# Will this change to a Trainium2 kernel pass its check?

The kernel runs 3 model parts in a row (gte, moonl, ernie) on the 8 cores of one Trainium2 chip. It is written with Tile and Bass and kept as a source tree under src/, which a build step joins into one file. The check builds it, runs it in the instruction-level simulator with the race detector on, and compares the outputs with a reference. The source before the change passes.

## The change

~~~diff
--- a/src/ernie/mlp.py
+++ b/src/ernie/mlp.py
@@ -14,6 +14,8 @@
             for t in range(8):
                 last = pe.matmul(out[:, f], w[:, t, f * 128 : f * 128 + 128], e.h2A[:, t, :], start=t == 0, stop=t == 7)
         last.then_inc(s.ep, 1)
+def pe_down(k):
+    pe, e, s = k.nc.tensor, k.e, k.s
     pe.wait_ge(s.eh, 2)
     y = k.bank.f32(7, 192).rearrange("p (t n) -> p t n", t=8)
     for m in range(8):
@@ -24,6 +26,8 @@
     act, e, s = k.nc.scalar, k.e, k.s
     act.wait_ge(s.ep, GATE)
     act.activation(e.eact[:], k.bank.f32(4, 72), ACT.Silu).then_inc(s.eh, 1)
+def act_part(k):
+    act, e, s = k.nc.scalar, k.e, k.s
     act.wait_ge(s.ep, DOWN)
     act.copy(e.epart[:], k.bank.f32(7, 192)).then_inc(s.ed, 1)
 def dve(k):
--- a/src/moonl/first.py
+++ b/src/moonl/first.py
@@ -70,7 +70,7 @@
         k.fill(1)
     last.then_inc(s.fd, 1)
     keys.pe(k, keys.REST)
-    k.fill(20)
+    k.fill(28)
     side.pe_rows(k)
 def act(k):
     act, m, s = k.nc.scalar, k.m, k.s
--- a/src/schedule.py
+++ b/src/schedule.py
@@ -83,8 +83,8 @@
     m_first.pool(k)
     e_oproj.pool(k)
     m_mlp.pool(k, (0, 1, 2))
+    m_rows.pool(k)
     e_mlp.pool(k)
-    m_rows.pool(k)
     m_rows.pool_done(k)
     for sem, sends in ((s.s_mpart, 3), (s.s_f2, 4), (s.sent, 17)):
         nc.gpsimd.wait_ge(sem, sends * SENT)
@@ -120,6 +120,7 @@
     e_oproj.pe(k)
     e_mlp.pe(k)
     m_rows.pe(k)
+    e_mlp.pe_down(k)
     e_mlp.finish_pe(k)
 def act(k):
     consts.act_loads(k)
@@ -146,6 +147,7 @@
     m_mlp.act_parts(k, (0, 1, 2))
     e_mlp.act(k)
     m_rows.act(k)
+    e_mlp.act_part(k)
     e_mlp.finish_act(k)
 def dve(k):
     k.pid_dve = k.nc.vector.partition_id()
@@ -175,11 +177,11 @@
     e_oproj.dve_rows(k)
     m_mlp.dve_own(k)
     e_oproj.dve_all(k)
-    e_mlp.dve(k)
     m_mlp.dve_sum(k)
     m_mlp.dve_last(k)
+    e_mlp.dve(k)
+    m_rows.dve(k)
     e_mlp.dve_part(k)
-    m_rows.dve(k)
     m_rows.dve_land(k)
     e_mlp.finish_dve(k)
 def run(tc, ins, outs):
~~~

## Review

The change splits pe_down and act_part out of src/ernie/mlp.py and reorders the calls in src/schedule.py. This look asks how the second part of src/schedule.py orders the pool, pe, act and dve stages around m_rows and e_mlp.

~~~text
$ cat -n src/schedule.py | sed -n '81,160p'
81	    m_attn.pool(k)
82	    m_oproj.pool(k)
83	    m_first.pool(k)
84	    e_oproj.pool(k)
85	    m_mlp.pool(k, (0, 1, 2))
86	    e_mlp.pool(k)
87	    m_rows.pool(k)
88	    m_rows.pool_done(k)
89	    for sem, sends in ((s.s_mpart, 3), (s.s_f2, 4), (s.sent, 17)):
90	        nc.gpsimd.wait_ge(sem, sends * SENT)
91	def pe(k):
92	    k.pid_pe = k.nc.tensor.partition_id()
93	    k.nc.tensor.wait_ge(k.s.ones, 1)
94	    warm.keep(k, 6, 7)
95	    g_turn.pe(k, (0, 1, 2))
96	    g_turn.pe_biases(k)
97	    g_turn.pe_tables(k)
98	    g_qkv.pe(k, 0)
99	    g_turn.pe(k, (3, 4))
100	    g_qkv.pe(k, 1)
101	    g_qkv.pe(k, 2)
102	    g_qkv.pe_values(k)
103	    g_attn.pe(k, k.ga)
104	    g_turn.pe_own(k)
105	    params.pe(k)
106	    g_oproj.pe(k)
107	    g_mlp.pe(k)
108	    m_inp.pe(k)
109	    m_proj.pe(k)
110	    g_rows.pe(k)
111	    g_side.pe_down(k)
112	    e_keys.pe(k, e_keys.EARLY)
113	    m_lift.pe(k)
114	    m_attn.pe(k, k.ma)
115	    m_oproj.pe(k)
116	    k.fill.give(m_mlp.steps(k))
117	    m_first.pe(k)
118	    e_qkv.pe(k)
119	    e_attn.pe(k)
120	    e_oproj.pe(k)
121	    e_mlp.pe(k)
122	    m_rows.pe(k)
123	    e_mlp.finish_pe(k)
124	def act(k):
125	    consts.act_loads(k)
126	    k.nc.scalar.preload_act_table_set("natural_log_exp_and_others")
127	    g_turn.act(k)
128	    g_qkv.act(k)
129	    attention.act(k, k.ga)
130	    g_turn.act_own(k)
131	    g_oproj.act(k)
132	    g_mlp.act(k)
133	    m_inp.act(k)
134	    m_proj.act(k)
135	    g_side.act_parts(k)
136	    e_keys.act(k, e_keys.EARLY)
137	    m_lift.act(k)
138	    attention.act(k, k.ma)
139	    m_oproj.act(k)
140	    m_first.act(k)
141	    e_qkv.act(k)
142	    m_mlp.act_up(k, (0,))
143	    e_attn.act(k)
144	    m_mlp.act_up(k, (1, 2))
145	    e_oproj.act(k)
146	    m_mlp.act_parts(k, (0, 1, 2))
147	    e_mlp.act(k)
148	    m_rows.act(k)
149	    e_mlp.finish_act(k)
150	def dve(k):
151	    k.pid_dve = k.nc.vector.partition_id()
152	    g_turn.dve(k)
153	    g_qkv.dve(k)
154	    attention.dve(k, k.ga)
155	    params.dve(k)
156	    g_oproj.dve(k)
157	    g_mlp.dve(k)
158	    m_inp.dve(k)
159	    g_side.dve_hidden(k)
160	    m_proj.dve(k)
~~~

The schedule lines show pool calling e_mlp before m_rows (lines 86 and 87), with line 90 waiting for sent at 17 sends. This look asks what src/moonl/rows.py waits on, increments and writes on each engine.

~~~text
$ cat -n src/moonl/rows.py | sed -n '1,80p'
1	from src.common import exchange
2	from src.common.exchange import FIRST_GOT
3	from src.moonl.mlp import P0
4	def landing(k, r):
5	    return k.m.land1[64 * (r // 4) : 64 * (r // 4) + 64, r % 4, :]
6	def half(k, x):
7	    return k.bank.bf(2 + x, 512, rows=(0, 64))
8	def pe(k):
9	    pe, m, s = k.nc.tensor, k.m, k.s
10	    pe.wait_ge(s.pt, P0 + 3)
11	    pe.wait_ge(s.y1, 1)
12	    for x in range(2):
13	        for t in range(4):
14	            last = pe.transpose(half(k, x)[:, t * 128 : t * 128 + 128], m.y1T[:, 4 * x + t, :], k.c.id[:])
15	        last.then_inc(s.rwp, 1)
16	def act(k):
17	    k.nc.scalar.wait_ge(k.s.rwp, 4)
18	    k.nc.scalar.copy(k.m.mrows[:, 512:1024], half(k, 1)).then_inc(k.s.rwa, 1)
19	def dve(k):
20	    k.nc.vector.wait_ge(k.s.rwp, 3)
21	    k.nc.vector.tensor_copy(k.m.mrows[:, 0:512], half(k, 0)).then_inc(k.s.rw, 1)
22	def dve_land(k):
23	    dve, m, s = k.nc.vector, k.m, k.s
24	    dve.wait_ge(s.rw, 4)
25	    dve.wait_ge(s.rwa, 1)
26	    dve.tensor_copy(landing(k, 0), m.mrows[:]).then_inc(s.rw, 1)
27	def pool(k):
28	    k.nc.gpsimd.wait_ge(k.s.rw, 4)
29	    k.nc.gpsimd.wait_ge(k.s.rwa, 1)
30	    exchange.to_first(k, [landing(k, r) for r in range(8)], k.m.mrows[:], k.s.l1)
31	def pool_done(k):
32	    pool, s = k.nc.gpsimd, k.s
33	    pool.wait_ge(s.rw, 5)
34	    pool.wait_ge(s.l1, FIRST_GOT)
35	    pool.sem_inc(s.done1, 1)
~~~

The schedule shows k.fill.give at line 116 ahead of m_first.pe at line 117, the stage whose fill count the change raises from 20 to 28. This look asks what m_first does around that fill and on the other engines.

~~~text
$ cat -n src/moonl/first.py | sed -n '1,80p'
1	from src.common import exchange
2	from src.common.consts import col
3	from src.common.exchange import GOT
4	from src.common.isa import ALU, BF, F32, cast, spread
5	from src.common.norms import TABLES, rms_act, rms_pe
6	from src.common.stream import landed
7	from src.ernie import keys
8	from src.gte import side
9	from src.moonl.config import CFG, FIRST, HIDDEN
10	from src.moonl.inp import x
11	SLOT = (1, 0, 2, 3)
12	OWN = SLOT.index(0)
13	N = 8 * FIRST
14	COLS = len(SLOT) * FIRST
15	def normed(k):
16	    return k.m.hF[:, :, 0 : N // 2].bitcast(BF).rearrange("p b (t n) -> p b t n", t=8)
17	def residual(k):
18	    return k.m.hF[:, :, N // 2 : N // 2 + N]
19	def down(k):
20	    return k.bank.f32(6, 8 * COLS).rearrange("p (m b n) -> p b m n", m=8, b=len(SLOT))
21	def columns(ap):
22	    return ap.rearrange("p (t n) -> p t n", t=8)
23	def own(k):
24	    return columns(residual(k)[:, OWN])
25	def dve_residual(k, out):
26	    dve = k.nc.vector
27	    for a, b in ((0, 6), (6, 8)):
28	        dve.tensor_tensor(own(k)[:, a:b], out[:, a:b, 0:FIRST], x(k, a, b - 1)[:, :, 0:FIRST], op=ALU.add).then_inc(k.s.fx, 1)
29	def act_norm(k):
30	    act, m, s = k.nc.scalar, k.m, k.s
31	    act.wait_ge(s.fx, 2)
32	    rms_act(k, 2, 1, own(k), columns(m.fsq[:]), m.frs[:], k.bank.f32(6, FIRST), 8, k.c.eps[:, 1:2])
33	def pe_squares(k):
34	    rms_pe(k, 2, 1, columns(k.m.fsq[:]), k.bank.f32(6, FIRST), range(8))
35	def dve_norm(k):
36	    dve, m, s = k.nc.vector, k.m, k.s
37	    dve.wait_ge(s.fx, 2)
38	    dve.tensor_tensor(columns(m.fxg[:]), own(k), cast(col(k, "moonl_g_m"), FIRST), op=ALU.mult).then_inc(s.ng, 1)
39	    dve.wait_ge(s.ng, 4)
40	    dve.wait_ge(s.nr, 4)
41	    dve.tensor_tensor(normed(k)[:, OWN], columns(m.fxg[:]), spread(m.frs[:], 1, 8), op=ALU.mult).then_inc(s.fh, 1)
42	def pool_send(k):
43	    m, s = k.m, k.s
44	    k.nc.gpsimd.wait_ge(s.fh, 1)
45	    exchange.to_die(k, [(x, m.hF[:, SLOT.index(x)], m.hF[:, OWN], s.xf1) for x in range(1, 4)], s.sent)
46	def pool_clear(k):
47	    k.nc.gpsimd.wait_ge(k.s.op, 1)
48	    k.nc.gpsimd.memset(k.m.mwd[:, 5], 0.0).then_inc(k.s.mz, 1)
49	    k.nc.gpsimd.memset(k.m.land1[:].bitcast(F32), 0.0).then_inc(k.s.mz, 1)
50	def pe(k):
51	    pe, m, s = k.nc.tensor, k.m, k.s
52	    for name in ("mwg", "mwu", "mwd"):
53	        landed(k, pe, name)
54	    pe.wait_ge(s.fh, 1)
55	    pe.wait_ge(s.xf1, 3 * GOT)
56	    for w, b in ((m.mwg, 4), (m.mwu, 5)):
57	        if b == 5:
58	            keys.copied(k, pe, keys.LAST[-1])
59	        out = k.bank.f32(b, len(HIDDEN) * COLS).rearrange("p (f b n) -> p f b n", f=len(HIDDEN), b=len(SLOT))
60	        for f, first in enumerate(HIDDEN):
61	            for t in range(8):
62	                last = pe.matmul(out[:, f], w[:, t, first : first + 128], normed(k)[:, :, t, :], start=t == 0, stop=t == 7)
63	        last.then_inc(s.fg, 1)
64	    side.pe_squares(k)
65	    pe.wait_ge(s.fa, 2)
66	    out = k.bank.f32(6, 8 * COLS).rearrange("p (m c) -> p m c", m=8)
67	    for f in range(len(HIDDEN)):
68	        for i in range(8):
69	            last = pe.matmul(out[:, i], m.mwd[:, f, i * 128 : i * 128 + 128], m.fhid[:, f, :], start=f == 0 and i == 0, stop=f == len(HIDDEN) - 1 and i == 7)
70	        k.fill(1)
71	    last.then_inc(s.fd, 1)
72	    keys.pe(k, keys.REST)
73	    k.fill(20)
74	    side.pe_rows(k)
75	def act(k):
76	    act, m, s = k.nc.scalar, k.m, k.s
77	    keys.act(k, keys.LAST)
78	    act.preload_act_table(CFG.FUNC)
79	    side.act_squares(k)
80	    act.wait_ge(s.fg, 1)
~~~

The schedule shows m_mlp.steps being given to the fill at line 116 of src/schedule.py. This look asks what those steps of src/moonl/mlp.py wait on and increment, and what its dve_sum, dve_last and pool parts do.

~~~text
$ cat -n src/moonl/mlp.py | sed -n '1,80p'
1	from src.common import exchange, mlp, norms
2	from src.common.exchange import GOT
3	from src.common.isa import ALU
4	from src.moonl.config import CFG
5	G0, D0, P0, U0 = 4, 5, 4, 6
6	def steps(k):
7	    pe, m, s = k.nc.tensor, k.m, k.s
8	    pe.wait_ge(s.no, norms.H2)
9	    pe.wait_ge(s.xx2, 3 * GOT)
10	    for g in range(len(CFG.GROUPS)):
11	        yield from mlp.up_steps(k, CFG, m.h2[:], m.mwg, m.mwu, g, G0)
12	    yield from mlp.down_steps(k, CFG, m.mhid, m.mwd, G0)
13	def act_up(k, groups, back=True):
14	    k.nc.scalar.preload_act_table(CFG.FUNC)
15	    for g in groups:
16	        mlp.up_act(k, CFG, k.m.mact, g, G0)
17	    if back:
18	        k.nc.scalar.preload_act_table_set(norms.TABLES)
19	def act_parts(k, runs):
20	    for j in runs:
21	        mlp.part_act(k, CFG, k.m.mpart, j, D0)
22	def dve_up(k, groups):
23	    for g in groups:
24	        mlp.up_dve(k, CFG, k.m.mact, k.m.mhid, g, G0)
25	def dve_own(k):
26	    mlp.own_dve(k, CFG, k.m.x2[:].rearrange("p t n -> p (t n)"), k.m.mu[:], D0)
27	def dve_sum(k):
28	    m, s = k.m, k.s
29	    mlp.sum_dve(k, CFG, m.mu[:], m.mrecv, m.mu[:], (s.xp2_1, s.xp2_2, s.xp2_3), U0 + 1)
30	def dve_last(k):
31	    dve, m, s = k.nc.vector, k.m, k.s
32	    x = CFG.ORDER[2]
33	    dve.wait_ge(s.su, U0 + 3)
34	    dve.wait_ge((s.xp2_1, s.xp2_2, s.xp2_3)[x - 1], GOT)
35	    dve.tensor_tensor(m.y1T[:].rearrange("p t n -> p (t n)"), m.mu[:], m.mrecv[:, x - 1], op=ALU.add).then_inc(s.y1, 1)
36	def pool(k, runs):
37	    m, s = k.m, k.s
38	    for j in runs:
39	        x = CFG.ORDER[j]
40	        k.nc.gpsimd.wait_ge(s.pt, P0 + j + 1)
41	        exchange.to_die(k, [(x, m.mrecv[:, x - 1], m.mpart[:, x - 1], (s.xp2_1, s.xp2_2, s.xp2_3)[x - 1])], s.s_mpart)
~~~

The steps in src/moonl/mlp.py call up_steps and down_steps of src/common/mlp.py, imported at its line 1. This look asks how many steps they yield and which waits, banks and increments each step holds.

~~~text
$ cat -n src/common/mlp.py | sed -n '1,80p'
1	from src.common.isa import ALU
2	SLOTS = 4
3	def bank(k, cfg, b, j):
4	    n = SLOTS * cfg.TOK
5	    return k.bank.f32(b, n, at=j * n)
6	def whole(k, cfg, b, g):
7	    return k.bank.f32(b, len(cfg.GROUPS[g]) * SLOTS * cfg.TOK)
8	def out(k, cfg, slot):
9	    return k.bank.f32(cfg.DOWN + slot, cfg.KT * cfg.TOK)
10	def up_steps(k, cfg, xp, wg, wu, g, g0):
11	    pe, s = k.nc.tensor, k.s
12	    if g >= 2:
13	        pe.wait_ge(s.hd, g0 + g - 1)
14	    for w, b, sem in ((wg, g % 2, s.gt), (wu, 2 + g % 2, s.up)):
15	        for j, f in enumerate(cfg.GROUPS[g]):
16	            first = cfg.TILES[f]
17	            dst = bank(k, cfg, b, j).rearrange("p (s n) -> p s n", s=SLOTS)
18	            for t in range(cfg.KT):
19	                last = pe.matmul(dst, w[:, t, first : first + 128], xp[:, :, t, :], start=t == 0, stop=t == cfg.KT - 1)
20	                if t == cfg.KT - 1 and f == cfg.GROUPS[g][-1]:
21	                    last.then_inc(sem, 1)
22	                yield
23	def up_act(k, cfg, buf, g, g0):
24	    act, s = k.nc.scalar, k.s
25	    src = whole(k, cfg, g % 2, g)
26	    act.wait_ge(s.gt, g0 + g + 1)
27	    if g >= 2:
28	        act.wait_ge(s.hd, g0 + g - 1)
29	    act.activation(buf[:, g % 2, : src.shape[1]], src, cfg.FUNC).then_inc(s.ga, 1)
30	def up_dve(k, cfg, buf, hid, g, g0):
31	    dve, s = k.nc.vector, k.s
32	    src, tiles = whole(k, cfg, 2 + g % 2, g), cfg.GROUPS[g]
33	    dve.wait_ge(s.up, g0 + g + 1)
34	    dve.wait_ge(s.ga, g0 + g + 1)
35	    dst = hid[:, tiles[0] : tiles[-1] + 1, :].rearrange("p m n -> p (m n)")
36	    dve.tensor_tensor(dst, buf[:, g % 2, : src.shape[1]], src, op=ALU.mult).then_inc(s.hd, 1)
37	def down_steps(k, cfg, hid, wd, g0):
38	    pe, s = k.nc.tensor, k.s
39	    for slot in cfg.ORDER:
40	        ps = out(k, cfg, slot)
41	        for g, tiles in enumerate(cfg.GROUPS):
42	            if slot == cfg.ORDER[0]:
43	                pe.wait_ge(s.hd, g0 + (max(g + 1, len(cfg.GROUPS) - 1) if cfg.DOWN < 4 else g + 1))
44	            for f in tiles:
45	                for m in range(cfg.KT):
46	                    last = pe.matmul(ps[:, m * cfg.TOK : (m + 1) * cfg.TOK], wd[:, f, m * 128 : (m + 1) * 128], hid[:, f, slot * cfg.TOK : (slot + 1) * cfg.TOK],
47	                                     start=f == 0 and m == 0, stop=f == len(cfg.TILES) - 1 and m == cfg.KT - 1)
48	                    if f == len(cfg.TILES) - 1 and m == cfg.KT - 1:
49	                        last.then_inc(s.dn, 1)
50	                    yield
51	def part_act(k, cfg, part, j, d0):
52	    act, s = k.nc.scalar, k.s
53	    x = cfg.ORDER[j]
54	    act.wait_ge(s.dn, d0 + j + 1)
55	    act.copy(part[:, x - 1], out(k, cfg, x)).then_inc(s.pt, 1)
56	def own_dve(k, cfg, x, u, d0):
57	    k.nc.vector.wait_ge(k.s.dn, d0 + SLOTS)
58	    k.nc.vector.tensor_tensor(u, x, out(k, cfg, 0), op=ALU.add).then_inc(k.s.su, 1)
59	def sum_dve(k, cfg, x, recv, u, arrived, u0):
60	    dve, s = k.nc.vector, k.s
61	    for j in range(2):
62	        slot = cfg.ORDER[j]
63	        dve.wait_ge(arrived[slot - 1], 16)
64	        if u0 + j:
65	            dve.wait_ge(s.su, u0 + j)
66	        dve.tensor_tensor(u, u if j else x, recv[:, slot - 1], op=ALU.add).then_inc(s.su, 1)
~~~

The up steps per group depend on GROUPS and KT of the moonl CFG, and the number of fill calls at line 70 of src/moonl/first.py on HIDDEN, imported at its line 9. This look asks for their values in src/moonl/config.py.

~~~text
$ grep -rnE . src/moonl/config.py
1:from types import SimpleNamespace
2:from src.common.isa import ACT
3:KT, TOK = 8, 64
4:HIDDEN = [128 * f for f in range(5)] + [576]
5:GROUPS = [(0, 1), (2, 3), (4, 5)]
6:FIRST = 3
7:FUNC = ACT.Silu
8:SCALE = 0.132680694
9:BLOCKS = 4
10:CFG = SimpleNamespace(KT=KT, TOK=TOK, TILES=HIDDEN, GROUPS=GROUPS, FUNC=FUNC, DOWN=0, ORDER=(1, 3, 2, 0))
~~~

The moonl config gives 32 steps per group, so with six steps at line 70 the old fill ends at 26 and the new at 34, which enters bank 1 earlier, at index g % 2 of line 14 in src/common/mlp.py. This look asks which bank side.pe_rows and the other side stages use.

~~~text
$ cat -n src/gte/side.py | sed -n '1,80p'
1	from src.common import exchange, norms
2	from src.common.consts import col
3	from src.common.exchange import GOT
4	from src.common.isa import ALU
5	from src.ernie import keys
6	from src.gte.config import CFG, HIDDEN, SIDE
7	COLS = 4 * SIDE
8	RUN, PART, SUMS = 5, 4, 3
9	def hidden(k, bank):
10	    return k.bank.f32(bank, len(HIDDEN) * COLS)
11	def down(k):
12	    return k.bank.f32(0, 6 * COLS).rearrange("p (m x n) -> p x m n", m=6, x=4)
13	def first_half(k, w, bank, sem):
14	    out = hidden(k, bank).rearrange("p (f x n) -> p f x n", f=len(HIDDEN), x=4)
15	    for f, first in enumerate(HIDDEN):
16	        for t in range(6):
17	            last = k.nc.tensor.matmul(out[:, f], w[:, t, first : first + 128], k.g.x1S[:, :, t, :], start=t == 0, stop=t == 5)
18	    last.then_inc(sem, 1)
19	def pe_gate(k):
20	    k.nc.tensor.wait_ge(k.s.no, norms.X1S)
21	    k.nc.tensor.wait_ge(k.s.xs1, 3 * GOT)
22	    first_half(k, k.g.wg, 2, k.s.gt)
23	def pe_up(k):
24	    first_half(k, k.g.wu, 3, k.s.up)
25	def act_gate(k):
26	    k.nc.scalar.wait_ge(k.s.gt, len(CFG.GROUPS) + 1)
27	    k.nc.scalar.activation(k.g.actS[:], hidden(k, 2), CFG.FUNC).then_inc(k.s.ga, 1)
28	def dve_hidden(k):
29	    dve, g, s = k.nc.vector, k.g, k.s
30	    dve.wait_ge(s.up, len(CFG.GROUPS) + 1)
31	    dve.wait_ge(s.ga, len(CFG.GROUPS) + 1)
32	    dve.tensor_tensor(g.hidS[:].rearrange("p f n -> p (f n)"), g.actS[:], hidden(k, 3), op=ALU.mult).then_inc(s.hd, 1)
33	def pe_down(k):
34	    pe, g, s = k.nc.tensor, k.g, k.s
35	    pe.wait_ge(s.hd, len(CFG.GROUPS) + 1)
36	    out = k.bank.f32(0, 6 * COLS).rearrange("p (m c) -> p m c", m=6)
37	    for m in range(6):
38	        for f in range(6):
39	            last = pe.matmul(out[:, m], g.wd[:, f, m * 128 : m * 128 + 128], g.hidS[:, f, :], start=f == 0, stop=f == 5)
40	    last.then_inc(s.dn, 1)
41	def act_parts(k):
42	    act, g, s = k.nc.scalar, k.g, k.s
43	    act.wait_ge(s.dn, RUN)
44	    act.copy(g.partS[:].rearrange("p x (m n) -> p x m n", m=6), down(k)[:, 1:4])
45	    act.copy(g.ownS[:], down(k)[:, 0]).then_inc(s.pt, 1)
46	def pool_parts(k):
47	    g, s = k.g, k.s
48	    k.nc.gpsimd.wait_ge(s.pt, PART)
49	    exchange.to_die(k, [(x, g.psumS[:, x - 1], g.partS[:, x - 1], s.xps) for x in range(1, 4)], s.sent)
50	def received(k):
51	    return k.g.psumS[:].rearrange("p x (t n) -> p x t n", t=6)
52	def pool_sum(k):
53	    pool, g, s = k.nc.gpsimd, k.g, k.s
54	    pool.wait_ge(s.no, norms.X1F)
55	    pool.wait_ge(s.xps, 3 * GOT)
56	    for j, more in enumerate((g.ownS[:], received(k)[:, 0], received(k)[:, 1])):
57	        if j:
58	            pool.wait_ge(s.su, SUMS + j)
59	        pool.tensor_tensor(g.x1F[:], g.x1F[:], more, op=ALU.add).then_inc(s.su, 1)
60	def dve_total(k):
61	    k.nc.vector.wait_ge(k.s.su, SUMS + 3)
62	    norms.ln_dve_sum(k, k.g.x1F[:], received(k)[:, 2], k.g.zbS[:], k.g.zS[:])
63	def sums(k):
64	    return k.bank.f32(6, SIDE, at=256), k.bank.f32(1, SIDE, at=256)
65	def pe_mean(k):
66	    norms.ln_pe_mean(k, [(k.s.zb, 3, k.g.zbS[:])], sums(k)[0])
67	def dve_center(k):
68	    norms.ln_dve_center(k, 2, 3, k.g.zS[:], k.g.cS[:], sums(k)[0])
69	def act_squares(k):
70	    norms.ln_act_squares(k, 2, k.g.cS[:], k.g.sqS[:])
71	def pool_gain(k):
72	    norms.ln_pool(k, 2, 3, k.g.cS[:], k.g.xgS[:], col(k, "gte_g_m"))
73	def pe_squares(k):
74	    norms.ln_pe_squares(k, 2, 3, k.g.sqS[:], sums(k)[1])
75	def act_rstd(k):
76	    norms.ln_act_rstd(k, 2, 3, 768, k.g.rsS[:], sums(k)[1], k.c.eps[:, 0:1])
77	def dve_out(k):
78	    norms.ln_dve_out(k, 2, 3, k.g.cS[:], k.g.xgS[:], k.g.rsS[:], col(k, "gte_b_m"), ((k.g.y0S[:], slice(0, SIDE)),))
79	def turned(k):
80	    return k.bank.bf(3, 768, rows=(0, SIDE))
~~~

The fill at line 73 of src/moonl/first.py stands right behind keys.pe with REST, so steps 27 to 34 follow that stage more closely. This look asks which banks src/ernie/keys.py uses and who copies them out.

~~~text
$ cat -n src/ernie/keys.py | sed -n '1,80p'
1	from src.common.stream import landed
2	GROUPS = [list(range(g, min(g + 4, 66))) for g in range(0, 66, 4)]
3	EARLY, LATE, LAST, REST = range(8), range(8, 12), range(12, 16), range(16, len(GROUPS))
4	BANKS = {EARLY: (4, 5, 6, 7), LATE: (2, 3, 4, 7), LAST: (2, 3, 7, 5), REST: (4,)}
5	ON_DVE = (0, 2, 4, 6, 9, 11, 13, 15)
6	ON_ACT = tuple(g for g in range(len(GROUPS)) if g not in ON_DVE)
7	HALF = 8
8	def where(g):
9	    part = next(x for x in BANKS if g in x)
10	    banks, i = BANKS[part], g - part[0]
11	    return banks[i % len(banks)], g - len(banks) if i >= len(banks) else None
12	def bank(k, g):
13	    return k.bank.f32(where(g)[0], 128 * len(GROUPS[g]))
14	def gates(gate, s, n):
15	    return [gate(sem, sum(g < n for g in groups)) for sem, groups in ((s.kev_d, ON_DVE), (s.kev_a, ON_ACT))]
16	def copied(k, engine, g):
17	    for sem, groups in ((k.s.kev_d, ON_DVE), (k.s.kev_a, ON_ACT)):
18	        if g in groups:
19	            engine.wait_ge(sem, groups.index(g) + 1)
20	def pe(k, part):
21	    pe, e, s = k.nc.tensor, k.e, k.s
22	    for g in part:
23	        if g == EARLY[0]:
24	            landed(k, pe, "kc")
25	            pe.wait_ge(s.lx, 1)
26	            pe.wait_ge(s.lz, 1)
27	            pe.wait_ge(s.rw, 1)
28	        if g == HALF:
29	            landed(k, pe, "kc2")
30	        copied(k, pe, where(g)[1])
31	        for x, n in enumerate(GROUPS[g]):
32	            last = pe.matmul(bank(k, g)[:, 128 * x : 128 * x + 128], e.kc[:, n // 11, n % 11, :], k.c.id[:], start=True, stop=True)
33	        last.then_inc(s.kp, 1)
34	def take(k, engine, copy, sem, groups, part):
35	    for g in part:
36	        if g in groups:
37	            engine.wait_ge(k.s.kp, g + 1)
38	            first = GROUPS[g][0]
39	            copy(k.e.kT[:, first : first + len(GROUPS[g])].rearrange("p t n -> p (t n)"), bank(k, g)).then_inc(sem, 1)
40	def act(k, part):
41	    take(k, k.nc.scalar, k.nc.scalar.copy, k.s.kev_a, ON_ACT, part)
42	def dve(k, part):
43	    take(k, k.nc.vector, k.nc.vector.tensor_copy, k.s.kev_d, ON_DVE, part)
~~~

The old fill of src/moonl/first.py ended inside bank 2 of group 0, whereas the new one passes to bank 1. This look asks what the rest of that file does on ACT, DVE and Pool, including reads of banks.

~~~text
$ cat -n src/moonl/first.py | sed -n '75,140p'
75	def act(k):
76	    act, m, s = k.nc.scalar, k.m, k.s
77	    keys.act(k, keys.LAST)
78	    act.preload_act_table(CFG.FUNC)
79	    side.act_squares(k)
80	    act.wait_ge(s.fg, 1)
81	    act.activation(m.fact[:], k.bank.f32(4, len(HIDDEN) * COLS), CFG.FUNC).then_inc(s.fa, 1)
82	    act.preload_act_table_set(TABLES)
83	    side.act_rstd(k)
84	    keys.act(k, keys.REST)
85	def dve(k):
86	    dve, m, s = k.nc.vector, k.m, k.s
87	    dve.wait_ge(s.fg, 2)
88	    dve.wait_ge(s.fa, 1)
89	    dve.tensor_tensor(m.fhid[:].rearrange("p f c -> p (f c)"), m.fact[:], k.bank.f32(5, len(HIDDEN) * COLS), op=ALU.mult).then_inc(s.fa, 1)
90	    dve.wait_ge(s.fd, 1)
91	    dve.tensor_copy(m.fpart[:].rearrange("p b (m n) -> p b m n", m=8), down(k)).then_inc(s.fp, 1)
92	    for j, x in enumerate((0, 1)):
93	        b = SLOT.index(x)
94	        dve.tensor_tensor(columns(m.fu[:, j]), columns(residual(k)[:, b]), down(k)[:, b], op=ALU.add).then_inc(s.fs, 1)
95	    flat = lambda ap: ap.rearrange("p j n -> p (j n)")
96	    side.dve_out(k)
97	    for x in range(1, 4):
98	        dve.wait_ge(s.fs, x + 1)
99	        dve.wait_ge((s.xp3_1, s.xp3_2, s.xp3_3)[x - 1], 2 * GOT if x == 3 else GOT)
100	        out = k.e.x6[:].rearrange("p j t n -> p (j t n)") if x == 3 else flat(m.fu[:])
101	        dve.tensor_tensor(out, flat(m.fu[:]), flat(m.frecv[:, x - 1]), op=ALU.add).then_inc(s.y3 if x == 3 else s.fs, 1)
102	def pool(k):
103	    m, s = k.m, k.s
104	    k.nc.gpsimd.wait_ge(s.fp, 1)
105	    two, three = SLOT.index(2), SLOT.index(3)
106	    exchange.to_die(k, [(1, m.frecv[:, 0], m.fpart[:, 0:2], s.xp3_1), (2, m.frecv[:, 1], m.fpart[:, two : three + 1], s.xp3_2),
107	                        (3, m.frecv[:, 2, 0], m.fpart[:, three], s.xp3_3), (3, m.frecv[:, 2, 1], m.fpart[:, two], s.xp3_3)], s.s_f2)
108	    side.pool_rows(k)
~~~

Line 64 of src/gte/side.py puts sums in bank 1 at column 256, and act_rstd reads it with no wait by PE before step 33; steps 33 and 34 write columns 0 to 255. This look asks how docs treat engines touching the same bank.

~~~text
$ grep -rnE 'zero.?region|pending.?zero|whole bank|same bank|start=True|2 ?KB bank|bank collision|PSUM bank' docs
(library or docs, not printed)
~~~

docs/trainium-docs/memories/02-psum.md line 11 names an error when PE writes and ACT or DVE reads one bank and quadrant at once. This look asks how docs say the simulator or detector treats such a pair.

~~~text
$ grep -rnE '([Cc]ollision|[Rr]ace detector|race check|detect_race).*|PSUM.*simulator|simulator.*PSUM' docs/trainium-docs/memories/02-psum.md
(library or docs, not printed)
~~~

Line 206 of docs/trainium-docs/memories/02-psum.md says unordered accesses of two engines to one bank and quadrant are reported whatever their bytes. The side.py view stopped at line 80, with pe_rows, dve_rows and pool_rows unseen. This look asks what side.pe_rows waits on, since it ordered the old first step in bank 1.

~~~text
$ cat -n src/gte/side.py | sed -n '79,100p'
79	def turned(k):
80	    return k.bank.bf(3, 768, rows=(0, SIDE))
81	def pe_rows(k):
82	    pe, s = k.nc.tensor, k.s
83	    pe.wait_ge(s.kev_a, len(keys.ON_ACT))
84	    pe.wait_ge(s.kev_d, len(keys.ON_DVE))
85	    pe.wait_ge(s.no, norms.Y0S)
86	    for t in range(6):
87	        last = pe.transpose(turned(k)[:, t * 128 : t * 128 + 128], k.g.y0S[:, t, :], k.c.id[:])
88	    last.then_inc(s.rwp, 1)
89	def dve_rows(k):
90	    dve, g, s = k.nc.vector, k.g, k.s
91	    dve.wait_ge(s.rwp, 2)
92	    dve.tensor_copy(g.rows[64:80], turned(k)).then_inc(s.rw, 1)
93	    dve.wait_ge(s.rw, 2)
94	    dve.tensor_copy(g.land0[:, 0, :], g.rows[:]).then_inc(s.rw, 1)
95	def pool_rows(k):
96	    k.nc.gpsimd.wait_ge(k.s.rw, 2)
97	    exchange.to_first(k, [k.g.land0[64:80, r, :] for r in range(8)], k.g.rows[64:80], k.s.l0)
~~~

Line 85 of src/gte/side.py shows that side.pe_rows waits for no at Y0S, which follows the read of bank 1; the new fill reaches bank 1 ahead of it. The moved ernie and moonl stages show no cycle in the lines read. Does the check report the bank 1 pair?

## Verdict

1. The change splits pe_down and act_part behind m_rows, reorders DVE and Pool, and raises the fill at src/moonl/first.py:73 from 20 to 28.
2. Reorder, waits: m_rows.pe needs pt and y1; dve_last precedes e_mlp.dve, m_rows.dve precedes dve_part, and Pool needs rw 4. No cycle follows.
3. Reorder, banks: the transposes use banks 2 and 3, Down bank 7.
4. Fill: each group has 2 x 2 x 8 = 32 steps. Old steps by line 73: 6 + 20 = 26, in bank 2. New: 6 + 28 = 34, so steps 33 and 34 write bank 1 (g % 2, src/common/mlp.py:14).
5. Bank 1 also holds side sums at column 256 (src/gte/side.py:64), read by ACT in side.act_rstd at src/moonl/first.py:83. Formerly side.pe_rows waited for no at Y0S before bank 1 was entered. Now no wait of PE in the lines read before step 33 follows that read: the ACT part of fa 2 precedes it, and keys REST has no copied wait. Columns 0 to 255 differ from 256, but the documented detector rule is by bank and quadrant. This weighs most: a data race.

Forecast: data race.

## The check

~~~text
tile_stack_gte_moonl_ernie.py: 46 modules, 2116 lines
E   concourse.bass_interp.WorkerRaceCondition: Worker process crashed during simulation: 1 (exit code 1), 2 (exit code 1), 3 (exit code 1), 4 (exit code 1), 5 (exit code 1), 6 (exit code 1), 7 (exit code 1), 8 (exit code 1)
E   Worker 1 raised bass_rust.PsumBankConflict: PSUM bank conflict (core 0): PE WRITE(banks) and the earlier Activation READ(banks) both use PSUM bank 1, partitions 0-31, and nothing orders them: the earlier instruction is Activation instruction #110 and engine PE is only synchronized with Activation instructions through #109. Two engines may not access one 2048-byte PSUM bank within the same 32-partition quadrant at the same time, reads included and whether or not their bytes overlap (here partitions 0-127 on Activation and 0-127 on PE): the bank is one single-ported RAM per partition and the hardware does not arbitrate. On trn2 the NEFF runs to completion and NRT reports TRAINIUM_NC_ERROR_TYPE_PSUM_COLLISION (NRT_EXEC_COMPLETED_WITH_ERR, code 1004), a colliding read can return corrupted data and a colliding Activation or DVE write is mostly dropped; measured for every pairing of a PE write, an Activation read or write and a DVE read or write in one block, clean across quadrants and across banks. Order the two with a semaphore wait, or put them on different banks. (neuron-cc's sched
E   Prior Instruction I-10197 : ACT Activation wait:S[ns]>=9 out=[dt.float32@timed_kernel/rsS_170_set:[[16, 128], [1, 16]]] in=[dt.float32@banks_set+768:[[4096, 128], [1, 16]], dt.float32@timed_kernel/eps_108_set:[[2, 128], [1, 1]], 0.0013020833333333333, 0] func=ActivationFunctionType.Ln  update:S[nl]++1 layer=timed_kernel
E   Current Instruction I-9256 :  PE Matmult out=[dt.float32@banks_set+512:[[4096, 128], [1, 256]]] in=[dt.bfloat16@timed_kernel/h2_215_set:[[2048, 128], [512, 4], [1, 64]], dt.bfloat16@timed_kernel/mwg_179_set+256:[[5632, 128], [1, 128]]] start_tensor_calc=True stop_tensor_calc=False tile_size=(128, 128) tile_position=(0, 0)  layer=timed_kernel
E   Prior READ AP: PhysicalAccessPattern(ap=[[4096, 128], [1, 16]], offset=768, dtype=dt.float32, dynamic_ap_info=None, memref='banks', memsetref='banks_set', shape_register=None, bass_ap=None)
E   Current WRITE AP: PhysicalAccessPattern(ap=[[4096, 128], [1, 256]], offset=512, dtype=dt.float32, dynamic_ap_info=None, memref='banks', memsetref='banks_set', shape_register=None, bass_ap=None)
E   Prior Instruction Traceback:
E     File "test_sim_stack_gte_moonl_ernie.py", line 1161, in test_tile_stack_gte_moonl_ernie
E       _rtest()
E     File "test_sim_stack_gte_moonl_ernie.py", line 867, in test_tile_stack_gte_moonl_ernie
E       _ret = tile_stack_gte_moonl_ernie_kernel(tc, ins, outs)
E     File "src/main.py:6, in tile_stack_gte_moonl_ernie_kernel
E       schedule__run(tc, ins, outs)
E     File "src/schedule.py:198, in schedule__run
E       program(k)
E     File "src/schedule.py:141, in schedule__act
E       moonl_first__act(k)
E     File "src/moonl/first.py:83, in moonl_first__act
E       gte_side__act_rstd(k)
E     File "src/gte/side.py:76, in gte_side__act_rstd
E       common_norms__ln_act_rstd(k, 2, 3, 768, k.g.rsS[:], gte_side__sums(k)[1], k.c.eps[:, 0:1])
E     File "src/common/norms.py:27, in common_norms__ln_act_rstd
E       common_norms__act_rstd(k, out, count, eps, ln + rms, rs)
E     File "src/common/norms.py:11, in common_norms__act_rstd
E       act.activation(rs, total, common_isa__ACT.Ln, bias=eps, scale=1.0 / count).then_inc(s.nl, 1)
E   Current Instruction Traceback:
E     File "test_sim_stack_gte_moonl_ernie.py", line 1161, in test_tile_stack_gte_moonl_ernie
E       _rtest()
E     File "test_sim_stack_gte_moonl_ernie.py", line 867, in test_tile_stack_gte_moonl_ernie
E       _ret = tile_stack_gte_moonl_ernie_kernel(tc, ins, outs)
E     File "src/main.py:6, in tile_stack_gte_moonl_ernie_kernel
E       schedule__run(tc, ins, outs)
E     File "src/schedule.py:198, in schedule__run
E       program(k)
E     File "src/schedule.py:117, in schedule__pe
E       moonl_first__pe(k)
E     File "src/moonl/first.py:73, in moonl_first__pe
E       k.fill(28)
E     File "src/common/fill.py:14, in __call__
E       self.taken += next(self.steps, self) is not self
...
E       yield from common_mlp__up_steps(k, moonl_config__CFG, m.h2[:], m.mwg, m.mwu, g, moonl_mlp__G0)
E     File "src/common/mlp.py:19, in common_mlp__up_steps
E       last = pe.matmul(dst, w[:, t, first : first + 128], xp[:, :, t, :], start=t == 0, stop=t == cfg.KT - 1)
E   (The other workers' errors are in this exception's `raised`, and on stderr.)
1 failed
~~~

## Finding the cause

The run answers yes: the PE write at src/common/mlp.py:19 and the ACT Ln read at src/common/norms.py:11 meet unordered in bank 1. This look asks which lines increment or wait on nl and nr, to see which count marks that Ln, and who else increments ef.

~~~text
$ grep -rnE 's\.(nl|nr|ef)\b' src
src/gte/mlp.py:17:    pe.wait_ge(s.nr, 1)
src/ernie/mlp.py:41:    dve.tensor_copy(e.parts[:, 0, :], e.epart[:]).then_inc(s.ef, 1)
src/ernie/mlp.py:57:    pe.wait_ge(s.ef, 2)
src/ernie/qkv.py:38:    dve.wait_ge(s.nr, 7)
src/ernie/oproj.py:49:    dve.tensor_copy(e.x2A[:, 0, :], e.ex2[:].rearrange("p t n -> p (t n)")).then_inc(s.ef, 1)
src/ernie/oproj.py:51:    dve.wait_ge(s.nr, 8)
src/moonl/first.py:40:    dve.wait_ge(s.nr, 4)
src/common/norms.py:11:    act.activation(rs, total, ACT.Ln, bias=eps, scale=1.0 / count).then_inc(s.nl, 1)
src/common/norms.py:12:    act.wait_ge(s.nl, n + 1)
src/common/norms.py:13:    act.activation(rs, rs, ACT.Exp, scale=-0.5).then_inc(s.nr, 1)
src/common/norms.py:44:    dve.wait_ge(s.nr, ln + rms + 1)
src/common/norms.py:61:    dve.wait_ge(s.nr, ln + rms + 1)
~~~

The output cut off the errors of the other workers. This look asks which conflict messages check.log holds.

~~~text
$ grep -rnE 'raised|PsumBankConflict|RaceCondition|SemaphoreRace|Worker [0-9]' check.log
16:Worker 2 failed:
80:Worker 8 failed:
144:Worker 4 failed:
208:Worker 5 failed:
272:Worker 3 failed:
336:Worker 6 failed:
400:Worker 1 failed:
464:Worker 7 failed:
541:E   concourse.bass_interp.WorkerRaceCondition: Worker process crashed during simulation: 1 (exit code 1), 2 (exit code 1), 3 (exit code 1), 4 (exit code 1), 5 (exit code 1), 6 (exit code 1), 7 (exit code 1), 8 (exit code 1)
542:E   Worker 1 raised bass_rust.PsumBankConflict: PSUM bank conflict (core 0): PE WRITE(banks) and the earlier Activation READ(banks) both use PSUM bank 1, partitions 0-31, and nothing orders them: the earlier instruction is Activation instruction #110 and engine PE is only synchronized with Activation instructions t
590:E   (The other workers' errors are in this exception's `raised`, and on stderr.)
~~~

warm.keep is called by finish_pe of src/ernie/mlp.py, behind the moved pe_down. This look asks which bank and operands warm.keep in src/common/warm.py touches.

~~~text
$ grep -rnE . src/common/warm.py
1:from src.common.isa import spread
2:def keep(k, n, bank):
3:    for _ in range(n):
4:        k.nc.tensor.matmul(k.bank.f32(bank, 512).rearrange("p (x n) -> p x n", x=4), k.c.ones[:], spread(k.c.ones[:], 1, 4), start=True, stop=True)
~~~

The count of nl that follows the Ln read depends on every stage that passes a number to act_rstd before it. This look asks where src/ calls act_rstd, ln_act_rstd and rms_act, and with which ln and rms numbers.

~~~text
$ grep -rnE 'act_rstd\(|rms_act\(' src
src/gte/side.py:75:def act_rstd(k):
src/gte/side.py:76:    norms.ln_act_rstd(k, 2, 3, 768, k.g.rsS[:], sums(k)[1], k.c.eps[:, 0:1])
src/gte/mlp.py:43:    norms.ln_act_rstd(k, 1, 0, 768, g.rs[:, 0:MAIN], sums(k, 0)[1][:, 0:MAIN], k.c.eps[:, 0:1])
src/gte/oproj.py:49:    norms.ln_act_rstd(k, 0, 0, 768, g.rs[:], sums(k, 1)[1], k.c.eps[:, 0:1])
src/ernie/qkv.py:11:    act_rstd(k, k.bank.f32(7, 6), 1024, k.c.eps[:, 1:2], 6, e.ers[:])
src/ernie/oproj.py:38:    act_rstd(k, k.bank.f32(5, 3), 1024, k.c.eps[:, 1:2], 7, e.ers2[:])
src/moonl/first.py:32:    rms_act(k, 2, 1, own(k), columns(m.fsq[:]), m.frs[:], k.bank.f32(6, FIRST), 8, k.c.eps[:, 1:2])
src/moonl/first.py:83:    side.act_rstd(k)
src/moonl/inp.py:12:    rms_act(k, 2, 0, x(k, 0, 5), m.msq[:], m.mrs[:], k.bank.f32(0, 64), 8, k.c.eps[:, 1:2])
src/moonl/oproj.py:40:    rms_act(k, 2, 2, m.x2[:], m.sq2[:], m.rs2[:], k.bank.f32(1, 64), 8, k.c.eps[:, 1:2])
src/common/norms.py:9:def act_rstd(k, total, count, eps, n, rs):
src/common/norms.py:25:def ln_act_rstd(k, ln, rms, count, rs, out, eps):
src/common/norms.py:27:    act_rstd(k, out, count, eps, ln + rms, rs)
src/common/norms.py:49:def rms_act(k, ln, rms, x, sq, rs, psum, tiles, eps):
src/common/norms.py:53:    act_rstd(k, psum, 128 * tiles, eps, ln + rms, rs)
~~~

The looks show nl raised at src/common/norms.py:11 by the Ln, with numbers 0 to 7 passed in, and side passing 2 + 3 = 5. Line 49 of src/ernie/oproj.py gives the other ef increment, and warm.keep writes bank 0 behind the eh wait. Does a wait for nl at 6 cure the pair?

The message names a PE write and an earlier Activation read of PSUM bank 1 that nothing orders. The read is the Ln of src/common/norms.py:11, issued by side.act_rstd at src/moonl/first.py:83 on the sums at column 256 of bank 1. The write is the matmul of src/common/mlp.py:19 in group 1. The loop at src/moonl/first.py:70 takes 6 steps and group 0 has 32, so k.fill(28) at line 73 takes steps 7 to 34, and steps 33 and 34 open bank 1. The old k.fill(20) ended at 26; step 33 then followed side.pe_rows, whose wait for no at Y0S follows that Ln. PE is synchronized only through the preceding Activation instruction, 109. Raising 20 to 28 set it off.

~~~diff
--- a/src/moonl/first.py
+++ b/src/moonl/first.py
@@ -70,7 +70,9 @@
         k.fill(1)
     last.then_inc(s.fd, 1)
     keys.pe(k, keys.REST)
-    k.fill(28)
+    k.fill(26)
+    pe.wait_ge(s.nl, 6)
+    k.fill(2)
     side.pe_rows(k)
 def act(k):
     act, m, s = k.nc.scalar, k.m, k.s
~~~

The kernel should pass. All 28 steps stay ahead of side.pe_rows; 6 + 26 = 32 end group 0, and PE enters bank 1 only after the Ln with number 5 raised nl to 6.

~~~text
tile_stack_gte_moonl_ernie.py: 46 modules, 2118 lines
E   concourse.bass_interp.WorkerRaceCondition: Worker process crashed during simulation: 1 (exit code 1), 2 (exit code 1), 3 (exit code 1), 4 (exit code 1), 5 (exit code 1), 6 (exit code 1), 8 (exit code 1)
E   Worker 1 raised bass_rust.PsumBankConflict: PSUM bank conflict (core 0): PE WRITE(banks) and the earlier DVE READ(banks) both use PSUM bank 3, partitions 0-31, and nothing orders them: the earlier instruction is DVE instruction #150 and engine PE is only synchronized with DVE instructions through #149. Two engines may not access one 2048-byte PSUM bank within the same 32-partition quadrant at the same time, reads included and whether or not their bytes overlap (here partitions 0-15 on DVE and 0-127 on PE): the bank is one single-ported RAM per partition and the hardware does not arbitrate. On trn2 the NEFF runs to completion and NRT reports TRAINIUM_NC_ERROR_TYPE_PSUM_COLLISION (NRT_EXEC_COMPLETED_WITH_ERR, code 1004), a colliding read can return corrupted data and a colliding Activation or DVE write is mostly dropped; measured for every pairing of a PE write, an Activation read or write and a DVE read or write in one block, clean across quadrants and across banks. Order the two with a semaphore wait, or put them on different banks. (neuron-cc's scheduler fences such pairs, in a 
E   Prior Instruction I-10523 : DVE TensorCopy wait:S[rwp]>=2 out=[dt.bfloat16@timed_kernel/rows_144_set+49152:[[768, 16], [1, 768]]] in=[dt.bfloat16@banks_set+3072:[[8192, 16], [1, 768]]]  update:S[rw]++1 layer=timed_kernel
E   Current Instruction I-9367 :  PE Matmult out=[dt.float32@banks_set+1536:[[4096, 128], [1, 256]]] in=[dt.bfloat16@timed_kernel/h2_215_set:[[2048, 128], [512, 4], [1, 64]], dt.bfloat16@timed_kernel/mwu_180_set+256:[[5632, 128], [1, 128]]] start_tensor_calc=True stop_tensor_calc=False tile_size=(128, 128) tile_position=(0, 0)  layer=timed_kernel
E   Prior READ AP: PhysicalAccessPattern(ap=[[8192, 16], [1, 768]], offset=3072, dtype=dt.bfloat16, dynamic_ap_info=None, memref='banks', memsetref='banks_set', shape_register=None, bass_ap=None)
E   Current WRITE AP: PhysicalAccessPattern(ap=[[4096, 128], [1, 256]], offset=1536, dtype=dt.float32, dynamic_ap_info=None, memref='banks', memsetref='banks_set', shape_register=None, bass_ap=None)
E   Prior Instruction Traceback:
E     File "test_sim_stack_gte_moonl_ernie.py", line 1161, in test_tile_stack_gte_moonl_ernie
E       _rtest()
E     File "test_sim_stack_gte_moonl_ernie.py", line 867, in test_tile_stack_gte_moonl_ernie
E       _ret = tile_stack_gte_moonl_ernie_kernel(tc, ins, outs)
E     File "src/main.py:6, in tile_stack_gte_moonl_ernie_kernel
E       schedule__run(tc, ins, outs)
E     File "src/schedule.py:198, in schedule__run
E       program(k)
E     File "src/schedule.py:170, in schedule__dve
E       gte_side__dve_rows(k)
E     File "src/gte/side.py:92, in gte_side__dve_rows
E       dve.tensor_copy(g.rows[64:80], gte_side__turned(k)).then_inc(s.rw, 1)
E   Current Instruction Traceback:
E     File "test_sim_stack_gte_moonl_ernie.py", line 1161, in test_tile_stack_gte_moonl_ernie
E       _rtest()
E     File "test_sim_stack_gte_moonl_ernie.py", line 867, in test_tile_stack_gte_moonl_ernie
E       _ret = tile_stack_gte_moonl_ernie_kernel(tc, ins, outs)
E     File "src/main.py:6, in tile_stack_gte_moonl_ernie_kernel
E       schedule__run(tc, ins, outs)
E     File "src/schedule.py:198, in schedule__run
E       program(k)
E     File "src/schedule.py:118, in schedule__pe
E       ernie_qkv__pe(k)
E     File "src/ernie/qkv.py:27, in ernie_qkv__pe
E       k.fill.beat(t, 5)
E     File "src/common/fill.py:16, in beat
E       self(i % every == every - 1)
E     File "src/common/fill.py:14, in __call__
E       self.taken += next(self.steps, self) is not self
E     File "src/moonl/mlp.py:11, in moonl_mlp__steps
E       yield from common_mlp__up_steps(k, moonl_config__CFG, m.h2[:], m.mwg, m.mwu, g, moonl_mlp__G0)
E     File "src/common/mlp.py:19, in common_mlp__up_steps
E       last = pe.matmul(dst, w[:, t, first : first + 128], xp[:, :, t, :], start=t == 0, stop=t == cfg.KT - 1)
E   (The other workers' errors are in this exception's `raised`, and on stderr.)
1 failed
~~~

The bank 1 pair is gone from the message, but the forecast of a pass failed: a PE write of step 49 now meets the DVE copy of turned in bank 3, a hazard that the review missed. It has the same origin, the fill running eight steps ahead. Does a wait for rw at 2 ahead of that step cure it?

The message names a PE write and an earlier DVE read of PSUM bank 3 that nothing orders. The read is the copy of turned at src/gte/side.py:92, which waits for rwp 2 and raises rw to 2. The write is the up matmul of group 1 at src/common/mlp.py:19, taken by the beat at src/ernie/qkv.py:27. Group 0 has 32 steps and the gate half of group 1 has 16, so step 49 is the first in bank 3. The old count was 26 + 6 + 10 + 3 + 2 = 47, so step 49 fell in src/ernie/attn.py behind er 3, which DVE raises after dve_rows. Now 34 + 6 = 40 precede the loop, and the ninth beat, j equal to 8, takes step 49. Raising 20 to 28 at src/moonl/first.py set it off.

~~~diff
--- a/src/ernie/qkv.py
+++ b/src/ernie/qkv.py
@@ -21,6 +21,8 @@
     pe.wait_ge(s.no, EH6)
     ps = k.bank.f32(4, 60).rearrange("p (j s n) -> p j s n", j=10, s=2)
     for j in range(10):
+        if j == 8:
+            pe.wait_ge(s.rw, 2)
         w, first = ((e.ewq, 128 * j), (e.ewk, 0), (e.ewv, 0))[max(0, j - 7)]
         for t in range(8):
             last = pe.matmul(ps[:, j], w[:, t, first : first + 128], e.eh6[:, :, t, :], start=t == 0, stop=t == 7)
~~~

The kernel should pass. PE enters bank 3 at step 49 only after the copy raised rw to 2. DVE reaches that copy right after e_qkv.dve, and the copy waits for rwp 2 from side.pe_rows, earlier on PE. Step 65 falls in e_attn behind hd 5.

~~~text
tile_stack_gte_moonl_ernie.py: 46 modules, 2120 lines
Relative error of output 0 in the simulator: 3.686e-03
Relative error of output 1 in the simulator: 6.474e-03
Relative error of output 2 in the simulator: 8.266e-03
1 passed
~~~

The fix was run again with one part left out at a time (lines of the changed kernel):
- src/ernie/qkv.py:24: needed; without it: E   concourse.bass_interp.WorkerRaceCondition: Worker process crashed during simulation: 1 (exit code 1), 2 (exit code 1), 3 (exit code 1), 4 (exit code 1), 5 (exit code 1), 6 (exit code 1), 7 (exit c
- src/moonl/first.py:73: needed; without it: E   concourse.bass_interp.WorkerRaceCondition: Worker process crashed during simulation: 1 (exit code 1), 2 (exit code 1), 3 (exit code 1), 4 (exit code 1), 5 (exit code 1), 6 (exit code 1), 7 (exit c

## Why

Raising the fill at src/moonl/first.py:73 from 20 to 28 put step 33, in PSUM bank 1, ahead of side.pe_rows, so nothing ordered that PE write after the Activation Ln of side.act_rstd; the first run reported PsumBankConflict for this pair. The version that passed keeps all 28 steps and the reordered stages, and adds PE waits for nl 6 and rw 2; with either part left out it failed again.

The first try slipped by ordering bank 1 alone: eight steps earlier, step 49, in bank 3, fell at src/ernie/qkv.py:27, where nothing ordered it after the DVE copy of turned.

Across these versions, the kernel passed when PE waits placed the first group 1 writes to banks 1 and 3 after the Ln and the copy, and failed when either order was missing.

Read before the verdict: src/schedule.py:81-160, src/moonl/rows.py:1-80, src/moonl/first.py:1-80, src/moonl/mlp.py:1-80, src/common/mlp.py:1-80, src/gte/side.py:1-80, src/ernie/keys.py:1-80, src/moonl/first.py:75-140, src/gte/side.py:79-100.
